# Will this change to a Trainium2 kernel pass its check?

The kernel runs 3 model parts in a row (swinl, fnetl, tinyllama) on the 8 cores of one Trainium2 chip. It is written with Tile and Bass and kept as a source tree under src/, which a build step joins into one file. The check builds it, runs it in the instruction-level simulator with the race detector on, and compares the outputs with a reference. The source before the change passes.

## The change

~~~diff
--- a/src/common/arena.py
+++ b/src/common/arena.py
@@ -8,7 +8,7 @@
     "w_mlp2": 16384,
     "w_l3": 69632,
     "out": 18432,
-    "x2": 17760,
+    "x2": 20576,
 }
 class Arena:
     def __init__(self, nc):
--- a/src/fnetl/tokens.py
+++ b/src/fnetl/tokens.py
@@ -28,33 +28,42 @@
     for h in range(8):
         inst = nc.tensor.matmul(k.arena.bank(bank)[:, :128], lhsT=window(k, h), rhs=t["red2"][:, a, 128 * h : 128 * h + 128], start=False, stop=h == 7, skip_group_check=True)
     k.at[f"v_{name}"] = k.pe.mark(inst)
-def normalize(k, name, a, bank, i, out):
+def normalize(k, *tiles):
     nc, t = k.nc, k.t
-    v, stat = k.arena.bank(bank)[:, :128], k.arena.bank(bank)[:, 128:130]
-    st, mv = t["st3"][:, a, :], t["mv3"][:, a, :]
-    k.dve.wait(k.at[f"v_{name}"], k.at["gains"])
-    k.dve.then(nc.vector.bn_stats(out=st, in_=v))
-    k.dve.then(nc.vector.bn_aggr(out=mv[:, 0:2], in_=st))
-    m = k.dve.mark(nc.vector.scalar_tensor_tensor(out=mv[:, 1:2], in0=mv[:, 0:1], scalar=mv[:, 0:1], in1=mv[:, 1:2], op0=OP.mult, op1=OP.add))
-    k.pe.wait(m)
-    m = k.pe.mark(nc.tensor.matmul(stat, lhsT=t["mean8"][:], rhs=mv[:, 0:2], start=False, stop=True, skip_group_check=True))
-    k.dve.wait(m)
-    k.dve.then(nc.vector.tensor_copy(mv[:, 2:4], stat))
-    m = k.dve.mark(nc.vector.scalar_tensor_tensor(out=mv[:, 4:5], in0=mv[:, 2:3], scalar=mv[:, 2:3], in1=mv[:, 3:4], op0=OP.mult, op1=OP.subtract, reverse1=True))
-    rstd = norm.rsqrt(k, mv[:, 5:6], mv[:, 4:5], m)
-    m = k.dve.mark(nc.vector.scalar_tensor_tensor(out=t["t1"][:, a, :], in0=v, scalar=mv[:, 2:3], in1=t["gains"][:, i, :], op0=OP.subtract, op1=OP.mult))
-    k.give([m], bank)
-    k.dve.wait(m, rstd)
-    return k.dve.mark(nc.vector.scalar_tensor_tensor(out=out, in0=t["t1"][:, a, :], scalar=mv[:, 5:6], in1=t["gains"][:, i + 1, :], op0=OP.mult, op1=OP.add))
-def first(k, a, bank):
-    k.at[f"x1hi{a}"] = normalize(k, f"yf{a}", a, bank, 0, k.t["x1hi"][:, a, :])
+    v = {a: k.arena.bank(bank) for _, a, bank, _, _ in tiles}
+    mv = {a: t["mv3"][:, a, :] for a in v}
+    ready, rstd, done = {}, {}, []
+    for name, a, *_ in tiles:
+        k.dve.wait(k.at[f"v_{name}"], k.at["gains"])
+        k.dve.then(nc.vector.bn_stats(out=t["st3"][:, a, :], in_=v[a][:, :128]))
+        k.dve.then(nc.vector.bn_aggr(out=mv[a][:, 0:2], in_=t["st3"][:, a, :]))
+        ready[a] = k.dve.mark(nc.vector.scalar_tensor_tensor(out=mv[a][:, 1:2], in0=mv[a][:, 0:1], scalar=mv[a][:, 0:1], in1=mv[a][:, 1:2], op0=OP.mult, op1=OP.add))
+    for a in v:
+        k.pe.wait(ready[a])
+        ready[a] = k.pe.mark(nc.tensor.matmul(v[a][:, 128:130], lhsT=t["mean8"][:], rhs=mv[a][:, 0:2], start=False, stop=True, skip_group_check=True))
+    for a in v:
+        k.dve.wait(ready[a])
+        k.dve.then(nc.vector.tensor_copy(mv[a][:, 2:4], v[a][:, 128:130]))
+        m = k.dve.mark(nc.vector.scalar_tensor_tensor(out=mv[a][:, 4:5], in0=mv[a][:, 2:3], scalar=mv[a][:, 2:3], in1=mv[a][:, 3:4], op0=OP.mult, op1=OP.subtract, reverse1=True))
+        rstd[a] = norm.rsqrt(k, mv[a][:, 5:6], mv[a][:, 4:5], m)
+    for _, a, bank, i, _ in tiles:
+        m = k.dve.mark(nc.vector.scalar_tensor_tensor(out=t["t1"][:, a, :], in0=v[a][:, :128], scalar=mv[a][:, 2:3], in1=t["gains"][:, i, :], op0=OP.subtract, op1=OP.mult))
+        k.give([m], bank)
+    for _, a, _, i, out in tiles:
+        k.dve.wait(m, rstd[a])
+        done.append(k.dve.mark(nc.vector.scalar_tensor_tensor(out=out, in0=t["t1"][:, a, :], scalar=mv[a][:, 5:6], in1=t["gains"][:, i + 1, :], op0=OP.mult, op1=OP.add)))
+    return done
+def first(k, blocks, banks):
+    done = normalize(k, *((f"yf{a}", a, bank, 0, k.t["x1hi"][:, a, :]) for a, bank in zip(blocks, banks)))
+    k.at.update({f"x1hi{a}": m for a, m in zip(blocks, done)})
+def second(k, blocks, banks):
+    done = normalize(k, *((f"red2_{a}", a, bank, 2, k.t["y1o"][:, a, :]) for a, bank in zip(blocks, banks)))
+    k.at.update({f"y1o{a}": m for a, m in zip(blocks, done)})
 def low_part(k, a):
     nc, t = k.nc, k.t
     m = k.dve.mark(nc.vector.scalar_tensor_tensor(out=t["x1f"][:, a, :], in0=t["t1"][:, a, :], scalar=t["mv3"][:, a, 5:6], in1=t["gains"][:, 1, :], op0=OP.mult, op1=OP.add))
     k.dve.wait(m, k.at[f"x1hi{a}"])
     k.at[f"x1lo{a}"] = k.dve.mark(nc.vector.tensor_tensor(out=t["x1lo"][:, a, :], in0=t["x1f"][:, a, :], in1=t["x1hi"][:, a, :], op=OP.subtract))
-def second(k, a, bank):
-    k.at[f"y1o{a}"] = normalize(k, f"red2_{a}", a, bank, 2, k.t["y1o"][:, a, :])
 def send_transposed(k, name, src, a, ready, bank, lane):
     nc, t = k.nc, k.t
     k.take(bank)
--- a/src/schedule.py
+++ b/src/schedule.py
@@ -97,77 +97,85 @@
     fourier.begin(k)
     mlp.up(k, "d", (4, 5, 6))
 def fnetl(k):
-    t = k.t
+    t, both = k.t, (k.dve, k.act)
     for i in range(3):
         fourier.add(k, i)
+    warm(k, 2, 0, hot(k))
     fourier.send_rows(k)
     k.stream.until("w_up30", *(k.at[f"redc{i}_sent"] for i in range(3)))
     fourier.positions(k, 2, 1, 7, k.dve)
-    fourier.channels(k, 2, 0, (k.dve, k.act))
+    warm(k, 1, 0, hot(k))
+    fourier.channels(k, 2, 0, both)
     fourier.send(k, 2)
-    ln_mid.send(k, "e", k.at["h2dg"])
-    fourier.positions(k, 0, 2, 2, k.act)
-    fourier.channels(k, 0, 4, (k.act, k.act))
-    fourier.channels(k, 1, 0, (k.act, k.act))
+    fourier.positions(k, 0, 2, 2, k.dve)
     tokens.begin_first(k, 2, 6)
+    for a in range(2):
+        fourier.channels(k, a, (4, 0)[a], both)
+        fourier.send(k, a)
     tokens.add(k, "yf2", 2, 6)
-    tokens.first(k, 2, 6)
+    tokens.first(k, (2,), (6,))
     k.stream.until("w_gate1", k.at["yf2_sent"])
     tokens.send_transposed(k, "xT2", t["x1hi"][:, 2, :], 2, k.at["x1hi2"], 7, k.dve)
-    for a in range(2):
-        fourier.send(k, a)
-    k.stream.until("w_up31", k.at["xT2_sent"])
+    mlp.critical_rows(k, 4)
     tokens.low_part(k, 2)
-    mlp.critical_rows(k, 2)
-    mlp.down(k, "d", (4, 0), (k.act, k.act))
-    fnetl_mlp.up(k, 2, 3, (3, 7, 2, 6))
-    fnetl_mlp.down(k, 2, 2, 4, (k.dve, k.act))
-    fnetl_mlp.send(k, 2)
-    k.stream.until("w_up32", k.at["red2_2_sent"])
     for a in range(2):
         tokens.begin_first(k, a, 2 + a)
+    mlp.down(k, "d", 0, 0, (k.act, k.act))
+    for a in range(2):
         tokens.add(k, f"yf{a}", a, 2 + a)
-        tokens.first(k, a, 2 + a)
-        tokens.send_transposed(k, f"xT{a}", t["x1hi"][:, a, :], a, k.at[f"x1hi{a}"], 7, k.dve)
+    tokens.first(k, (0, 1), (2, 3))
+    mlp.down(k, "d", 1, 4, (k.act, k.act))
+    k.stream.until("w_up31", k.at["xT2_sent"])
+    for a in range(2):
+        tokens.send_transposed(k, f"xT{a}", t["x1hi"][:, a, :], a, k.at[f"x1hi{a}"], (7, 6)[a], k.dve)
         tokens.low_part(k, a)
-    mlp.up(k, "e", (4, 5, 0))
+    fnetl_mlp.up(k, 2, 3, (2, 3, 0, 1))
+    fnetl_mlp.down(k, 2, 2, 4, both)
+    fnetl_mlp.send(k, 2)
+    k.stream.until("w_gate2", k.at["red2_2_sent"])
     tokens.begin_second(k, 2, 6)
+    fnetl_mlp.up(k, 0, 2, (2, 3))
     tokens.add(k, "red2_2", 2, 6)
-    tokens.second(k, 2, 6)
+    tokens.second(k, (2,), (6,))
     tokens.send_transposed(k, "z", t["y1o"][:, 2, :], 2, k.at["y1o2"], 7, k.dve)
     inputs.scale(k, 6)
-    tokens.send_rows(k, 2)
+    mlp.down(k, "d", 2, 0, (k.act, k.act))
     for i in range(3):
         mlp.send(k, "d", i)
-    k.stream.until("w_up33", k.at["z_sent"])
-    mlp.down(k, "e", (4, 0), (k.act, k.act))
-    for i in range(2):
-        mlp.send(k, "e", i)
-    k.pool.wait(k.at["v_yf1"], k.at["y0c1"])
-    down.pad(k)
+    for a in range(2):
+        fnetl_mlp.down(k, a, 0, (4, 2)[a], (k.act, k.act))
+        fnetl_mlp.send(k, a)
 def tinyllama(k):
     inputs.transposed(k)
-    fnetl_mlp.up(k, 0, 2, (2, 3))
+    ln_mid.send(k, "e", k.at["z"])
+    tokens.send_rows(k, 2)
+    k.stream.until("w_up33", k.at["z_sent"])
+    gate_up.matmuls(k, range(8))
+    mlp.up(k, "e", (6, 7, 2))
+    gate_up.matmuls(k, range(8, 12))
+    for i in range(2):
+        mlp.down(k, "e", i, (6, 2)[i], (k.act, k.act))
+        mlp.send(k, "e", i)
+    k.stream.until("w_dn3_3", *(k.at[f"rede{i}_sent"] for i in range(2)))
+    mlp.finish(k, "d", 6, ((32, 64), (64, 80)), k.at["y0c0"], k.at["y0c1"])
     for a in range(2):
-        fnetl_mlp.down(k, a, 0, (6, 2)[a], (k.act, k.act))
-        fnetl_mlp.send(k, a)
-    k.stream.until("w_dn3_3", *(k.at[f"rede{i}_sent"] for i in range(2)))
-    gate_up.matmuls(k, 0, {})
+        tokens.begin_second(k, a, 2 + a)
+        tokens.add(k, f"red2_{a}", a, 2 + a)
+    tokens.second(k, (0, 1), (2, 3))
+    gate_up.matmuls(k, range(12, 16), (0,))
     gate_up.silu(k, 0)
-    mlp.finish(k, "d", 2, ((32, 64), (64, 80)), k.at["y0c0"], k.at["y0c1"])
-    mlp.send_rows(k, "y0ng", 32, k.at["y0d1"])
-    gate_up.matmuls(k, 1, {3: lambda: mlp.finish(k, "e", 2, ((0, 32),)), 6: lambda: gate_up.transpose(k, 0)})
-    mlp.send_last_rows(k, k.at["y0e1"])
+    for a in range(2):
+        tokens.send_rows(k, a)
+    mlp.finish(k, "e", 6, ((0, 32),))
+    mlp.send_rows(k, k.at["y0d1"], k.at["y0e1"])
+    k.pool.wait(k.at["y0c1"])
+    down.pad(k)
+    gate_up.matmuls(k, range(12, 16), (1,))
     gate_up.silu(k, 1)
+    gate_up.transpose(k, 0)
     down.first_half(k)
-    for a in range(2):
-        tokens.begin_second(k, a, 4 + a)
-        tokens.add(k, f"red2_{a}", a, 4 + a)
     gate_up.transpose(k, 1)
     down.second_half(k)
-    for a in range(2):
-        tokens.second(k, a, 4 + a)
-        tokens.send_rows(k, a)
     k.rank_act = k.nc.scalar.partition_id()
     down.finish(k)
 
--- a/src/stores.py
+++ b/src/stores.py
@@ -1,5 +1,5 @@
 ARRIVALS = {
-    "y0g": ("y0ng", "y0ng_own", "y0e"),
+    "y0g": ("y0ng", "y0ng_own"),
     "y1g": ("y1g0", "y1g1", "y1g2"),
     **{f"y2g{n}": (f"y2_{n}",) for n in range(4)},
 }
--- a/src/swinl/mlp.py
+++ b/src/swinl/mlp.py
@@ -28,21 +28,19 @@
     src = out.rearrange("p (r a b) -> p r a b", a=blocks, b=16)
     k.at[f"hid{batch}{m}"] = k.act.mark(k.nc.scalar.activation(dst, src, ACT.Gelu_apprx_tanh, bias=col(k, "b_up", m)))
     k.give([k.at[f"hid{batch}{m}"]], bank)
-def down(k, batch, banks, lanes):
+def down(k, batch, i, b0, lanes):
     nc, t = k.nc, k.t
     k.pe.wait(k.at["w_dn1"], *(k.at[f"hid{batch}{m}"] for m in range(HIDDEN_TILES)))
-    lo, hi = BATCHES[batch]
-    for i in range(hi - lo):
-        done, b0 = [], banks[i % len(banks)]
-        k.take(b0, b0 + 1)
-        for n, lane in enumerate(lanes):
-            out = k.arena.bank(b0 + n)[:, :384]
-            for m in range(HIDDEN_TILES):
-                inst = nc.tensor.matmul(out, lhsT=t["hid" + batch][:, m, i, :], rhs=t["w_dn1"][:, m, 384 * n : 384 * n + 384], start=m == 0, stop=m == 2)
-            lane.wait(k.pe.mark(inst))
-            done.append(copy(k, lane, t["part" + batch][:, i, 384 * n : 384 * n + 384], out))
-            k.give([done[n]], b0 + n)
-        k.at[f"part{batch}{i}"] = done
+    k.take(b0, b0 + 1)
+    done = []
+    for n, lane in enumerate(lanes):
+        out = k.arena.bank(b0 + n)[:, :384]
+        for m in range(HIDDEN_TILES):
+            inst = nc.tensor.matmul(out, lhsT=t["hid" + batch][:, m, i, :], rhs=t["w_dn1"][:, m, 384 * n : 384 * n + 384], start=m == 0, stop=m == 2)
+        lane.wait(k.pe.mark(inst))
+        done.append(copy(k, lane, t["part" + batch][:, i, 384 * n : 384 * n + 384], out))
+        k.give([done[n]], b0 + n)
+    k.at[f"part{batch}{i}"] = done
 def down_channels(k, banks):
     nc, t = k.nc, k.t
     k.pe.wait(k.at["w_dn1"], *(k.at[f"hidc{m}"] for m in range(HIDDEN_TILES)))
@@ -92,8 +90,6 @@
         k.act.wait(k.pe.mark(inst))
         k.at[f"y0c{n}"] = copy(k, k.act, t["y0"][64:128, 384 * n : 384 * n + 384], out[64:128, :])
         k.give([k.at[f"y0c{n}"]], b0 + n)
-def send_rows(k, name, lo, *after):
-    to_rank0(k, name, lambda r: [(k.t["y0g"][lo:128, r, :], k.t["y0"][lo:128, :])], *after)
-def send_last_rows(k, *after):
-    k.exchange.send("y0e", k.t["y0g"][:32], k.t["y0"][:32, :], *after, repeat="R p c -> S p R c")
+def send_rows(k, *after):
+    to_rank0(k, "y0ng", lambda r: [(k.t["y0g"][:, r, :], k.t["y0"][:])], *after)
 
--- a/src/tinyllama/gate_up.py
+++ b/src/tinyllama/gate_up.py
@@ -2,22 +2,25 @@
 from src.tinyllama.config import CHUNKS
 from src.tinyllama.inputs import ORDER
 BANKS = ((0, 1), (4, 5))
-def matmuls(k, c, between):
+def matmuls(k, tiles, chunks=(0, 1)):
     nc, t = k.nc, k.t
-    lo, hi = CHUNKS[c]
-    k.take(*BANKS[c])
-    for i, kt in enumerate(ORDER):
+    for c in chunks:
+        if tiles[0] == 0:
+            k.take(*BANKS[c])
+    for i in tiles:
+        kt = ORDER[i]
         k.pe.wait(k.at[f"hT3_{kt}"], k.at[f"w_gate{kt // 4}"], k.at[f"w_up3{kt // 4}"])
-        for b, w in zip(BANKS[c], ("w_gate", "w_up3")):
-            inst = nc.tensor.matmul(k.arena.bank(b)[:, : hi - lo], lhsT=t["hT3"][:, kt, :], rhs=t[w][:, kt, lo:hi], start=i == 0, stop=i == 15)
-        if i in between:
-            between[i]()
-    k.at[f"gu{c}"] = k.pe.mark(inst)
+        for c in chunks:
+            lo, hi = CHUNKS[c]
+            for b, w in zip(BANKS[c], ("w_gate", "w_up3")):
+                inst = nc.tensor.matmul(k.arena.bank(b)[:, : hi - lo], lhsT=t["hT3"][:, kt, :], rhs=t[w][:, kt, lo:hi], start=i == 0, stop=i == 15)
+            if i == 15:
+                k.at[f"gu{c}"] = k.pe.mark(inst)
 def silu(k, c):
     nc, t = k.nc, k.t
     lo, hi = CHUNKS[c]
     g, u = (k.arena.bank(b)[:, : hi - lo] for b in BANKS[c])
-    th, gated = t["th"][:, lo:hi], t["gated"][:, : hi - lo]
+    th, gated = t["th"][:, lo:hi], t["gated"][:, lo:hi]
     k.act.wait(k.at[f"gu{c}"], k.at["rms"])
     k.dve.wait(k.act.mark(nc.scalar.activation(th, g, ACT.Tanh, scale=t["rms"][:, 0:1])), k.at["rms"])
     k.dve.then(nc.vector.scalar_tensor_tensor(out=gated, in0=th, scalar=1.0, in1=g, op0=OP.add, op1=OP.mult))
--- a/src/tinyllama/plan.py
+++ b/src/tinyllama/plan.py
@@ -16,7 +16,7 @@
     ("hidT3", "w_in", 4608, [128, 6, 128], BF16),
     ("part3", "w_in", 6912, [128, 2048], BF16),
     ("y2", "w_in", 21248, [128, 512], BF16),
-    ("gated", "w_in", 22272, [128, 384], F32),
+    ("gated", "x2", 17760, [128, 704], F32),
     *((f"y2g{n}", "x2", 7680 + 1024 * n, [128, 512], BF16) for n in range(4)),
 ]
 
~~~

## Review

Nothing has been printed yet besides the change itself. The change enlarges x2 to 20576 bytes, moves gated into x2, merges the row sends into y0ng and reorders the schedule. The first matter is the order of instructions before the change. What does src/schedule.py emit in lines 1 to 80, and which stream and warm calls precede the changed part?

~~~text
$ cat -n src/schedule.py | sed -n '1,80p'
1	from src import stores
2	from src.common import consts
3	from src.common.kernel import Kernel
4	from src.common.types import ACT
5	from src.common.warm import warm
6	from src.fnetl import config as fnetl_config
7	from src.fnetl import fourier
8	from src.fnetl import loads as fnetl_loads
9	from src.fnetl import mlp as fnetl_mlp
10	from src.fnetl import plan as fnetl_plan
11	from src.fnetl import tables, tokens
12	from src.swinl import attention, ln_in, ln_mid
13	from src.swinl import loads as swinl_loads
14	from src.swinl import mix, mlp, oproj
15	from src.swinl import plan as swinl_plan
16	from src.tinyllama import down, gate_up, inputs
17	from src.tinyllama import loads as tiny_loads
18	from src.tinyllama import plan as tiny_plan
19	def run(tc, ins, outs):
20	    k = Kernel(tc, ins)
21	    for plan in (consts.PLAN, swinl_plan.PLAN, fnetl_plan.PLAN, tiny_plan.PLAN):
22	        k.put(plan)
23	    done = {}
24	    with tc.tile_critical(name="stack", done=done):
25	        start(k)
26	        swinl(k)
27	        fnetl(k)
28	        tinyllama(k)
29	        k.close(done, stores.arrivals(k))
30	    stores.run(k, outs)
31	def hot(k):
32	    return k.t["w_up1"][:].rearrange("p k c -> p (k c)")[:, :512]
33	def start(k):
34	    nc, t = k.nc, k.t
35	    for loads in (
36	        swinl_loads.stream(k),
37	        fnetl_loads.stream_tables(k),
38	        swinl_loads.stream_later(k),
39	        fnetl_loads.stream(k),
40	        tiny_loads.stream_gate_up(k),
41	        tiny_loads.stream_down(k),
42	    ):
43	        k.stream.add(loads)
44	    nc.scalar.preload_act_table(ACT.Exp)
45	    swinl_loads.small(k)
46	    k.stream.until("w_k1")
47	    swinl_loads.tables(k, k.sp_side, 1, 2)
48	    k.stream.until("w_o")
49	    k.rank = nc.sync.partition_id()
50	    swinl_loads.small_late(k)
51	    fnetl_loads.small(k)
52	    tiny_loads.small(k)
53	    k.stream.until("w_dn1")
54	    fnetl_loads.channels(k, "cos_d", k.sp_side, k.rank)
55	    consts.first(k)
56	    k.pe.wait(k.at["ident"])
57	    warm(k, 46, 7, t["ident"], 128)
58	    ln_in.normalize(k)
59	    ln_in.columns(k)
60	    warm(k, 8, 7, t["ident"], 128)
61	    consts.reversal(k)
62	    k.at["v_ones"] = k.pool.mark(nc.gpsimd.memset(t["v"][:, :, :, 32:33], 1.0))
63	    nc.gpsimd.remote_dma_hostgen_rebase()
64	    ln_in.transposed(k)
65	    consts.windows(k)
66	    k.exchange.send("x_got", t["x_got"][:], t["xw"][:], k.at["x0"], k.at["x1"], k.at["w_v2"], rearrange="R (S b) h f -> S (R b) h f")
67	    consts.small(k, fnetl_config.EPS)
68	    fnetl_loads.channels(k, "sin_d", k.pool_side, nc.gpsimd.partition_id())
69	def swinl(k):
70	    nc = k.nc
71	    attention.run(k)
72	    nc.scalar.preload_act_table(ACT.Gelu_apprx_tanh)
73	    k.stream.until("w_dn2", k.at["mix_got2_sent"])
74	    tables.transpose(k, (2, 3, 6))
75	    oproj.begin(k)
76	    tables.spread(k, 7)
77	    consts.mean8(k, 2)
78	    inputs.gain(k, 3)
79	    mix.transpose(k, 0, 4)
80	    ln_in.more_columns(k)
~~~

The change raises x2 from 17760 to 20576 bytes in src/common/arena.py. How are regions placed, how is the total checked, and how are banks handed out?

~~~text
$ cat -n src/common/arena.py | sed -n '1,37p'
1	from src.common.types import F32
2	ZONES = {
3	    "const": 7680,
4	    "w_in": 24576,
5	    "w_o": 9216,
6	    "w_mlp1": 9216,
7	    "w_dft": 32768,
8	    "w_mlp2": 16384,
9	    "w_l3": 69632,
10	    "out": 18432,
11	    "x2": 17760,
12	}
13	class Arena:
14	    def __init__(self, nc):
15	        self.nc, at, self.base = nc, 0, {}
16	        total = sum(ZONES.values())
17	        self.slab = nc.alloc_sbuf_tensor("arena_slab", [128, total // 4], F32)
18	        start = nc.sbuf_base - total
19	        for zone, size in ZONES.items():
20	            self.base[zone] = start + at
21	            at += size
22	        self.psum = nc.alloc_psum_tensor("arena_psum", [128, 8 * 512], F32)
23	        self.span = {}
24	    def put(self, name, zone, offset, shape, dtype):
25	        size = 4 if dtype == F32 else 2
26	        for n in shape[1:]:
27	            size *= n
28	        assert offset % 32 == 0 and offset + size <= ZONES[zone], (name, offset, size)
29	        t = self.nc.alloc_sbuf_tensor_at(name, list(shape), dtype, offset=self.base[zone] + offset)
30	        self.span[name] = self.base[zone] + offset, self.base[zone] + offset + size
31	        return t
32	    def aliases(self, name):
33	        lo, hi = self.span[name]
34	        return [n for n, (a, b) in self.span.items() if n != name and a < hi and lo < b]
35	    def bank(self, b, n=1, dtype=F32):
36	        ap = self.psum[:, b * 512 : (b + n) * 512]
37	        return ap if dtype == F32 else ap.bitcast(dtype)
~~~

The changed code relies on take, give and at. How do take and give in src/common/kernel.py record the bank releases, and on which engine does take wait?

~~~text
$ cat -n src/common/kernel.py | sed -n '1,38p'
1	from src.common.arena import Arena
2	from src.common.exchange import Exchange
3	from src.common.lanes import Lane
4	from src.common.stream import Side, Stream
5	class Kernel:
6	    def __init__(self, tc, ins):
7	        self.tc, self.nc, self.ins = tc, tc.nc, ins
8	        nc = tc.nc
9	        self.pe, self.act, self.dve = Lane(tc, nc.tensor, "pe"), Lane(tc, nc.scalar, "act"), Lane(tc, nc.vector, "dve")
10	        self.pool, self.sp = Lane(tc, nc.gpsimd, "pool"), Lane(tc, nc.sync, "sp")
11	        self.arena = Arena(nc)
12	        self.t, self.at, self.sent = {}, {}, []
13	        self.bank_free = {b: () for b in range(8)}
14	        self.stream, self.exchange = Stream(self), Exchange(self)
15	        self.act_side, self.pool_side, self.sp_side = Side(self, self.act, "aside"), Side(self, self.pool, "pside"), Side(self, self.sp, "sside")
16	    def put(self, plan):
17	        for name, zone, offset, shape, dtype in plan:
18	            self.t[name] = self.arena.put(name, zone, offset, shape, dtype)
19	    def take(self, *banks):
20	        for b in banks:
21	            self.pe.wait(*self.bank_free[b])
22	    def give(self, marks, *banks):
23	        for b in banks:
24	            self.bank_free[b] = tuple(marks)
25	    def close(self, done, early):
26	        for sem, n in self.sent:
27	            self.pool.wait((sem, n))
28	        self.pool.mark(self.nc.gpsimd.memset(self.t["tiny"][:, 2:3], 0.0))
29	        early = dict(early)
30	        for name in list(early):
31	            for other in self.arena.aliases(name):
32	                early.setdefault(other, early[name])
33	        rest = [self.arena.psum[:]] + [t[:] for n, t in self.t.items() if n not in early]
34	        for lane in (self.pe, self.act, self.dve, self.pool):
35	            done[lane.sem, lane.n] = list(rest)
36	        for name, marks in early.items():
37	            for sem, n in marks:
38	                done.setdefault((sem, n), []).append(self.t[name][:])
~~~

src/common/arena.py sums the zones to the slab, and take waits on pe only for the marks recorded by the last give. The slab grows to 208480 bytes as the sum of the zones with x2 at 20576, and the sum is not yet measured against capacity. Which capacity per partition do the pages in docs/ state?

~~~text
$ grep -rnE '(per partition|each partition|SBUF).{0,60}(KiB|KB|bytes|MiB)|(KiB|KB) .{0,30}(per partition|each partition)' docs
(library or docs, not printed)
~~~

docs/trainium-docs/memories/01-sbuf.md gives 224 KiB per partition for this chip, against a slab of 208480 bytes. Placement inside x2 must also be settled, because gated moves there at offset 17760 with 704 F32 columns. Which tiles does src/tinyllama/plan.py put in each zone, and at which offsets?

~~~text
$ cat -n src/tinyllama/plan.py | sed -n '1,21p'
1	from src.common.types import BF16, F32
2	PLAN = [
3	    ("w_gate", "w_l3", 0, [128, 16, 704], BF16),
4	    ("w_up3", "w_l3", 22528, [128, 16, 704], BF16),
5	    ("w_dn3", "w_l3", 45056, [128, 6, 2048], BF16),
6	    ("g_rows", "const", 7168, [16, 128], BF16),
7	    ("g_col", "const", 7424, [128, 16], F32),
8	    ("ms", "const", 7488, [128, 8], F32),
9	    ("rms_own", "w_dft", 32320, [128, 2], F32),
10	    ("rms", "w_dft", 32352, [128, 2], F32),
11	    ("square", "w_dft", 32384, [128, 128], BF16),
12	    ("hT3", "w_dft", 0, [128, 16, 128], BF16),
13	    ("th", "w_dft", 4096, [128, 704], F32),
14	    ("hid3", "w_dft", 6912, [128, 704], BF16),
15	    ("red3", "w_in", 0, [96, 2048], BF16),
16	    ("hidT3", "w_in", 4608, [128, 6, 128], BF16),
17	    ("part3", "w_in", 6912, [128, 2048], BF16),
18	    ("y2", "w_in", 21248, [128, 512], BF16),
19	    ("gated", "w_in", 22272, [128, 384], F32),
20	    *((f"y2g{n}", "x2", 7680 + 1024 * n, [128, 512], BF16) for n in range(4)),
21	]
~~~

gated ends at 17760 + 704 * 4 = 20576, the new zone size. Which tiles does src/fnetl/plan.py put in x2 and w_in?

~~~text
$ cat -n src/fnetl/plan.py | sed -n '1,31p'
1	from src.common.types import BF16, F32
2	PLAN = [
3	    ("cs", "w_dft", 0, [128, 2, 1024], BF16),
4	    ("tT", "w_dft", 4096, [128, 3, 2, 384], BF16),
5	    ("t_rows", "w_dft", 8704, [128, 2, 3, 384], BF16),
6	    ("rows2", "w_l3", 33280, [1, 4, 1024], BF16),
7	    ("w_up2", "w_mlp2", 0, [128, 8, 512], BF16),
8	    ("w_dn2", "w_mlp2", 8192, [128, 4, 1024], BF16),
9	    ("gains", "x2", 13824, [128, 4, 128], BF16),
10	    ("b_dn2", "x2", 14848, [1, 1024], BF16),
11	    ("wone", "x2", 17152, [1, 256], BF16),
12	    ("b_up2b", "const", 5280, [128, 4], BF16),
13	    ("b_up2", "const", 5312, [128, 4], F32),
14	    ("x1o", "w_dft", 30528, [128, 3, 96], BF16),
15	    ("xs", "w_dft", 29184, [128, 3, 128], BF16),
16	    ("pq", "w_dft", 27648, [128, 2, 384], BF16),
17	    ("xrow", "x2", 7680, [16, 3, 8, 128], BF16),
18	    ("part2", "w_o", 0, [128, 3, 1024], BF16),
19	    ("red2", "w_dft", 13312, [128, 3, 1024], BF16),
20	    ("x1hi", "w_o", 6144, [128, 3, 128], BF16),
21	    ("x1lo", "w_o", 6912, [128, 3, 128], BF16),
22	    ("y1o", "w_o", 7680, [128, 3, 128], BF16),
23	    ("st3", "w_dft", 32128, [128, 3, 6], F32),
24	    ("mv3", "w_dft", 32224, [128, 3, 8], F32),
25	    ("x1f", "w_in", 19200, [128, 3, 128], F32),
26	    ("hid2", "w_dft", 8704, [128, 4, 3, 128], BF16),
27	    ("t1", "w_dft", 11776, [128, 3, 128], F32),
28	    ("xTo", "w_dft", 31104, [128, 3, 128], BF16),
29	    ("xT", "w_dft", 19456, [128, 3, 8, 128], BF16),
30	    ("y1g", "out", 12288, [128, 3, 1024], BF16),
31	]
~~~

The order in which banks are handed over in the token part depends on code the diff shows in part. The old src/fnetl/tokens.py is needed whole. What do begin_first, add, begin_second, send_transposed and send_rows wait for and take?

~~~text
$ cat -n src/fnetl/tokens.py | sed -n '1,70p'
1	from src.common import norm
2	from src.common.lanes import copy
3	from src.common.types import BF16, OP
4	def window(k, h, name="wsel"):
5	    return k.t[name][:, 128 - 16 * h : 256 - 16 * h]
6	def eps(k, bank):
7	    k.nc.tensor.matmul(k.arena.bank(bank)[:, 128:130], lhsT=k.t["ones_f"][:], rhs=k.t["eps_row"][:, :2], start=False, stop=False, skip_group_check=True)
8	def begin_first(k, a, bank):
9	    nc, t = k.nc, k.t
10	    k.take(bank)
11	    k.pe.wait(k.at["xrow"], k.at["consts"], k.at["mean8"])
12	    x = t["xrow"][:, a].rearrange("b r (j c) -> b j r c", c=16)
13	    for h in range(8):
14	        nc.tensor.matmul(k.arena.bank(bank)[:, :128], lhsT=window(k, h)[:16], rhs=x[:, h], start=h == 0, stop=False, skip_group_check=True)
15	def begin_second(k, a, bank):
16	    nc, t = k.nc, k.t
17	    k.take(bank)
18	    k.pe.wait(k.at[f"x1hi{a}"], k.at[f"x1lo{a}"], k.at["rows2"])
19	    v = k.arena.bank(bank)[:, :128]
20	    for h in range(8):
21	        nc.tensor.matmul(v, lhsT=window(k, h, "wone"), rhs=t["b_dn2"][:, 128 * h : 128 * h + 128], start=h == 0, stop=False, skip_group_check=True)
22	    for name in ("x1hi", "x1lo"):
23	        nc.tensor.matmul(v, lhsT=t["ident"][:], rhs=t[name][:, a, :], start=False, stop=False, skip_group_check=True)
24	def add(k, name, a, bank):
25	    nc, t = k.nc, k.t
26	    eps(k, bank)
27	    k.pe.wait(k.at[name])
28	    for h in range(8):
29	        inst = nc.tensor.matmul(k.arena.bank(bank)[:, :128], lhsT=window(k, h), rhs=t["red2"][:, a, 128 * h : 128 * h + 128], start=False, stop=h == 7, skip_group_check=True)
30	    k.at[f"v_{name}"] = k.pe.mark(inst)
31	def normalize(k, name, a, bank, i, out):
32	    nc, t = k.nc, k.t
33	    v, stat = k.arena.bank(bank)[:, :128], k.arena.bank(bank)[:, 128:130]
34	    st, mv = t["st3"][:, a, :], t["mv3"][:, a, :]
35	    k.dve.wait(k.at[f"v_{name}"], k.at["gains"])
36	    k.dve.then(nc.vector.bn_stats(out=st, in_=v))
37	    k.dve.then(nc.vector.bn_aggr(out=mv[:, 0:2], in_=st))
38	    m = k.dve.mark(nc.vector.scalar_tensor_tensor(out=mv[:, 1:2], in0=mv[:, 0:1], scalar=mv[:, 0:1], in1=mv[:, 1:2], op0=OP.mult, op1=OP.add))
39	    k.pe.wait(m)
40	    m = k.pe.mark(nc.tensor.matmul(stat, lhsT=t["mean8"][:], rhs=mv[:, 0:2], start=False, stop=True, skip_group_check=True))
41	    k.dve.wait(m)
42	    k.dve.then(nc.vector.tensor_copy(mv[:, 2:4], stat))
43	    m = k.dve.mark(nc.vector.scalar_tensor_tensor(out=mv[:, 4:5], in0=mv[:, 2:3], scalar=mv[:, 2:3], in1=mv[:, 3:4], op0=OP.mult, op1=OP.subtract, reverse1=True))
44	    rstd = norm.rsqrt(k, mv[:, 5:6], mv[:, 4:5], m)
45	    m = k.dve.mark(nc.vector.scalar_tensor_tensor(out=t["t1"][:, a, :], in0=v, scalar=mv[:, 2:3], in1=t["gains"][:, i, :], op0=OP.subtract, op1=OP.mult))
46	    k.give([m], bank)
47	    k.dve.wait(m, rstd)
48	    return k.dve.mark(nc.vector.scalar_tensor_tensor(out=out, in0=t["t1"][:, a, :], scalar=mv[:, 5:6], in1=t["gains"][:, i + 1, :], op0=OP.mult, op1=OP.add))
49	def first(k, a, bank):
50	    k.at[f"x1hi{a}"] = normalize(k, f"yf{a}", a, bank, 0, k.t["x1hi"][:, a, :])
51	def low_part(k, a):
52	    nc, t = k.nc, k.t
53	    m = k.dve.mark(nc.vector.scalar_tensor_tensor(out=t["x1f"][:, a, :], in0=t["t1"][:, a, :], scalar=t["mv3"][:, a, 5:6], in1=t["gains"][:, 1, :], op0=OP.mult, op1=OP.add))
54	    k.dve.wait(m, k.at[f"x1hi{a}"])
55	    k.at[f"x1lo{a}"] = k.dve.mark(nc.vector.tensor_tensor(out=t["x1lo"][:, a, :], in0=t["x1f"][:, a, :], in1=t["x1hi"][:, a, :], op=OP.subtract))
56	def second(k, a, bank):
57	    k.at[f"y1o{a}"] = normalize(k, f"red2_{a}", a, bank, 2, k.t["y1o"][:, a, :])
58	def send_transposed(k, name, src, a, ready, bank, lane):
59	    nc, t = k.nc, k.t
60	    k.take(bank)
61	    k.pe.wait(ready)
62	    pt = k.arena.bank(bank, dtype=BF16)[:, :128]
63	    m = k.pe.mark(nc.tensor.transpose(pt, src, t["ident"][:]))
64	    lane.wait(m)
65	    done = copy(k, lane, t["xTo"][:, a, :], pt)
66	    k.give([done], bank)
67	    k.exchange.send(name, t["xT"][:, a], t["xTo"][:, a, :], done, repeat="R p f -> S p R f")
68	def send_rows(k, a, *after):
69	    dst = k.t["y1g"][:, a, :].rearrange("p (h c) -> p h c", h=8)
70	    k.exchange.send(f"y1g{a}", dst, k.t["y1o"][:, a, :], k.at[f"y1o{a}"], *after, repeat="R (h b) c -> S (R b) h c", sizes={"h": 8})
~~~

The Swin MLP is the part where down is split per block and the last rows are sent together. What do up, send and finish in src/swinl/mlp.py wait for, and which tiles do they write?

~~~text
$ cat -n src/swinl/mlp.py | sed -n '1,80p'
1	from src.common.gather import to_rank0
2	from src.common.lanes import copy
3	from src.common.types import ACT, OP
4	from src.swinl.config import BATCHES, HIDDEN_TILES
5	from src.swinl.ln_in import col
6	def up(k, batch, banks):
7	    nc, t = k.nc, k.t
8	    lo, hi = BATCHES[batch]
9	    blocks, arrivals = hi - lo, k.at[f"h2{batch}g"]
10	    w = t["w_up1"][:].rearrange("p k (c m) -> p k m c", m=HIDDEN_TILES)
11	    k.pe.wait(k.at["w_up1"])
12	    step = 6 // len(arrivals)
13	    outs, last = [], {}
14	    for i, arrived in enumerate(arrivals):
15	        for m in range(HIDDEN_TILES):
16	            if i == 0:
17	                k.take(banks[m])
18	                outs.append(k.arena.bank(banks[m])[:, : 128 * blocks])
19	            k.pe.wait(arrived)
20	            for kt in range(step * i, step * i + step):
21	                last[m] = nc.tensor.matmul(outs[m], lhsT=w[:, kt, m, :], rhs=t[f"h2{batch}g"][:, :, kt, :], start=kt == 0, stop=kt == 5)
22	            if i == len(arrivals) - 1:
23	                gelu(k, batch, m, outs[m], k.pe.mark(last[m]), banks[m])
24	def gelu(k, batch, m, out, ready, bank):
25	    blocks = BATCHES[batch][1] - BATCHES[batch][0]
26	    k.act.wait(ready)
27	    dst = k.t["hid" + batch][:, m].rearrange("p a (r b) -> p r a b", b=16)
28	    src = out.rearrange("p (r a b) -> p r a b", a=blocks, b=16)
29	    k.at[f"hid{batch}{m}"] = k.act.mark(k.nc.scalar.activation(dst, src, ACT.Gelu_apprx_tanh, bias=col(k, "b_up", m)))
30	    k.give([k.at[f"hid{batch}{m}"]], bank)
31	def down(k, batch, banks, lanes):
32	    nc, t = k.nc, k.t
33	    k.pe.wait(k.at["w_dn1"], *(k.at[f"hid{batch}{m}"] for m in range(HIDDEN_TILES)))
34	    lo, hi = BATCHES[batch]
35	    for i in range(hi - lo):
36	        done, b0 = [], banks[i % len(banks)]
37	        k.take(b0, b0 + 1)
38	        for n, lane in enumerate(lanes):
39	            out = k.arena.bank(b0 + n)[:, :384]
40	            for m in range(HIDDEN_TILES):
41	                inst = nc.tensor.matmul(out, lhsT=t["hid" + batch][:, m, i, :], rhs=t["w_dn1"][:, m, 384 * n : 384 * n + 384], start=m == 0, stop=m == 2)
42	            lane.wait(k.pe.mark(inst))
43	            done.append(copy(k, lane, t["part" + batch][:, i, 384 * n : 384 * n + 384], out))
44	            k.give([done[n]], b0 + n)
45	        k.at[f"part{batch}{i}"] = done
46	def down_channels(k, banks):
47	    nc, t = k.nc, k.t
48	    k.pe.wait(k.at["w_dn1"], *(k.at[f"hidc{m}"] for m in range(HIDDEN_TILES)))
49	    done = []
50	    for j in range(6):
51	        b = banks[j % len(banks)]
52	        k.take(b)
53	        out = k.arena.bank(b)[:, :384]
54	        for m in range(HIDDEN_TILES):
55	            inst = nc.tensor.matmul(out, lhsT=t["w_dn1"][:, m, 128 * j : 128 * j + 128], rhs=t["hidc"][:, m].rearrange("p a r -> p (a r)"), start=m == 0, stop=m == 2)
56	        lane = (k.dve, k.act)[j % 2]
57	        lane.wait(k.pe.mark(inst))
58	        done.append(copy(k, lane, t["partc"][:, j, :], out))
59	        k.give(done[-1:], b)
60	        if j % 2:
61	            dst, src = (t[name][:, j - 1 : j + 1, :].rearrange("p k r -> p (k r)") for name in ("redc", "partc"))
62	            k.exchange.send(f"redc{j // 2}", dst, src, done[-2:], rearrange="R (S b) f -> S (R b) f")
63	def send(k, batch, i, *after):
64	    dst, src = (k.t[name + batch][:, i, :] for name in ("red", "part"))
65	    k.exchange.send(f"red{batch}{i}", dst, src, k.at[f"part{batch}{i}"], *after, rearrange="R (S b) f -> S (R b) f")
66	def finish(k, batch, b0, rows, *after):
67	    nc, t = k.nc, k.t
68	    lo, hi = BATCHES[batch]
69	    k.take(b0, b0 + 1)
70	    for n in range(2):
71	        c, out = slice(384 * n, 384 * n + 384), k.arena.bank(b0 + n)[:, :384]
72	        nc.tensor.matmul(out, lhsT=t["ones"][:], rhs=t["b_dn1"][:, c], start=True, stop=False)
73	        for g in range(lo, hi):
74	            k.pe.wait(k.at[f"red{batch}{g - lo}"])
75	            at = 128 - 16 * g
76	            inst = nc.tensor.matmul(out, lhsT=t["wsel"][:, at : at + 128], rhs=t["red" + batch][:, g - lo, c], start=False, stop=g == hi - 1)
77	        k.dve.wait(k.pe.mark(inst), k.at["x1s1"], *after)
78	        for r0, r1 in rows:
79	            done = k.dve.mark(nc.vector.tensor_tensor(out=t["y0"][r0:r1, c], in0=out[r0:r1, :], in1=t["x1"][r0:r1, c], op=OP.add))
80	        k.give([done], b0 + n)
~~~

The change also drops the wait on v_yf1 and moves the pad. What does pad write in src/tinyllama/down.py, and which banks do first_half, second_half and finish use?

~~~text
$ cat -n src/tinyllama/down.py | sed -n '1,46p'
1	from src.common.lanes import copy
2	from src.common.types import OP
3	from src.tinyllama.config import HID_TILES
4	BANKS = (6, 7, 0, 1)
5	SUM = 4
6	def part(k, n, tiles):
7	    nc, t = k.nc, k.t
8	    for m in tiles:
9	        w = 64 if m == HID_TILES - 1 else 128
10	        inst = nc.tensor.matmul(k.arena.bank(BANKS[n]), lhsT=t["hidT3"][:w, m, :], rhs=t["w_dn3"][:w, m, 512 * n : 512 * n + 512], start=m == 0, stop=m == HID_TILES - 1)
11	    return inst
12	def first_half(k):
13	    k.take(*BANKS)
14	    k.pe.wait(k.at["hidT3_0"], k.at["w_dn3_0"], k.at["w_dn3_1"])
15	    for n in range(4):
16	        part(k, n, range(3))
17	def second_half(k):
18	    t = k.t
19	    k.pe.wait(k.at["hidT3_1"], *(k.at[f"w_dn3_{i}"] for i in range(4)))
20	    for n in range(4):
21	        m = k.pe.mark(part(k, n, range(3, HID_TILES)))
22	        lane, c = (k.dve, k.act)[n % 2], slice(512 * n, 512 * n + 512)
23	        lane.wait(m, *(k.at[f"redd{i}_sent"] for i in range(3)))
24	        bank = k.arena.bank(BANKS[n])
25	        done = copy(k, lane, t["part3"][:, c], bank)
26	        k.give([done], BANKS[n])
27	        k.exchange.send(f"red3_{n}", t["red3"][:, c], t["part3"][32:, c], done, rearrange="R (S b) f -> S (R b) f")
28	def pad(k):
29	    for n in range(4):
30	        k.at["y2g_zero"] = k.pool.mark(k.nc.gpsimd.memset(k.t[f"y2g{n}"][:32, :], 0.0))
31	def finish(k):
32	    nc, t = k.nc, k.t
33	    k.take(SUM)
34	    y = k.arena.bank(SUM)
35	    for n in range(4):
36	        k.pe.wait(k.at[f"red3_{n}"])
37	        rows = slice(32 * n, 32 * n + 32)
38	        m = k.pe.mark(nc.tensor.matmul(y[rows, :], lhsT=t["wsel12"][:], rhs=t["red3"][:, 512 * n : 512 * n + 512], start=True, stop=True, skip_group_check=True))
39	        lane = (k.dve, k.act)[n % 2]
40	        lane.wait(m)
41	        done = copy(k, lane, t["y2"][rows, :], y[rows, :])
42	        k.exchange.send(f"y2g_{n}", t[f"y2g{n}"][32:, :], t["y2"][32 * n : 32 * n + 12, :], done, repeat="R b f -> S (R b) f")
43	    for n in range(4):
44	        got, z = t[f"y2g{n}"][:], t["y1g"][:, 2, 512 * (n % 2) : 512 * (n % 2) + 512]
45	        k.dve.wait(k.at[f"y2g_{n}"], k.at["y2g_zero"], k.at["y1g2"])
46	        k.at[f"y2_{n}"] = k.dve.mark(nc.vector.tensor_tensor(out=got, in0=got, in1=z, op=OP.add))
~~~

The merged row send depends on to_rank0. Which engine, offsets and semaphores does src/common/gather.py use?

~~~text
$ cat -n src/common/gather.py | sed -n '1,26p'
1	from concourse.libnrt import ArmIdentity
2	from concourse.replica_groups import CoreAddress, get_dma_mask_from_physical, logical_to_physical_core_id
3	def route(arm):
4	    phys = logical_to_physical_core_id(arm.logical - arm.logical % 8, arm.node_id_4)
5	    to = CoreAddress.from_physical(phys)
6	    return to.pnc, to.rid, get_dma_mask_from_physical(arm.pa.phys, phys)
7	def to_rank0(k, name, pieces, *after):
8	    got, sent = k.tc.alloc_semaphore(f"{name}_got", fresh=True), k.tc.alloc_semaphore(f"{name}_sent")
9	    n, g = len(pieces(0)), k.nc.gpsimd
10	    chip = [ArmIdentity(i, n=512) for i in range(8)]
11	    total = n * sum(route(arm)[2].bit_count() for arm in chip if arm.logical % 8)
12	    k.pool.wait(*after)
13	    for arm in g.switch_core_id():
14	        rank = arm.logical % 8
15	        engines = 0
16	        if rank:
17	            pid, rid, mask = route(arm)
18	            engines = mask.bit_count()
19	            for dst, src in pieces(rank):
20	                g.remote_dma(dst, src, remote_sem=got, local_sem=sent, pid=pid, routing_id=rid, dma_engine_mask=mask)
21	            g.sem_inc(got, total)
22	        if engines < 16:
23	            g.sem_inc(sent, n * (16 - engines))
24	    k.at[name] = got, total
25	    k.sent.append((sent, 16 * n))
26	    k.at[name + "_own"] = k.pool_side.load(pieces(0))
~~~

to_rank0 waits on the pool for its marks, raises got by a total over the seven senders, and loads its own piece through pool_side. y0g now rests on y0ng and y0ng_own alone. The end of src/swinl/mlp.py was not in the lines read, and critical_rows moves from banks 2 and 3 to banks 4 and 5. What does critical_rows in lines 80 to 98 take, read and wait for, and which y0 rows does it write?

~~~text
$ cat -n src/swinl/mlp.py | sed -n '80,98p'
80	        k.give([done], b0 + n)
81	        k.at[f"y0{batch}{n}"] = done
82	def critical_rows(k, b0):
83	    nc, t = k.nc, k.t
84	    k.take(b0, b0 + 1)
85	    k.pe.wait(k.at["xrow"], k.at["consts"])
86	    for n in range(2):
87	        out = k.arena.bank(b0 + n)[:, :384]
88	        for a in range(3):
89	            at = 128 - 16 * (5 + a)
90	            x = t["xrow"][:, a].rearrange("b r (j c) -> b j r c", c=16)[:, 3 * n : 3 * n + 3]
91	            inst = nc.tensor.matmul(out, lhsT=t["wsel"][:16, at : at + 128], rhs=x, start=a == 0, stop=a == 2)
92	        k.act.wait(k.pe.mark(inst))
93	        k.at[f"y0c{n}"] = copy(k, k.act, t["y0"][64:128, 384 * n : 384 * n + 384], out[64:128, :])
94	        k.give([k.at[f"y0c{n}"]], b0 + n)
95	def send_rows(k, name, lo, *after):
96	    to_rank0(k, name, lambda r: [(k.t["y0g"][lo:128, r, :], k.t["y0"][lo:128, :])], *after)
97	def send_last_rows(k, *after):
98	    k.exchange.send("y0e", k.t["y0g"][:32], k.t["y0"][:32, :], *after, repeat="R p c -> S p R c")
~~~

critical_rows reads xrow on pe. The capacity remains to be closed. Does docs/ state a part of the 224 KiB that allocators may not use?

~~~text
$ grep -rnE '(reserve[sd]?|usable|sbuf_top|unavailable|headroom|dynamic DMA|scratch).{0,80}(KiB|KB|bytes|SBUF)|(KiB|bytes|SBUF).{0,60}(reserved|usable)' docs/trainium-docs
(library or docs, not printed)
~~~

docs/trainium-docs/memories/01-sbuf.md line 288 gives about 207.87 KiB usable, against 208480 / 1024 = 203.59 KiB of slab, so capacity closes for the slab. Does the check on the changed kernel agree with the answer passes?

## Verdict

1. The change reorders schedule.py, interleaves two normalizations, gives gated its own x2 bytes and merges the y0 sends.
2. Memory: gated lies at 17760 to 17760 + 704 * 4 = 20576, past the other x2 tiles listed. The slab is 208480 bytes, 203.59 KiB, under the documented 207.87 KiB. The old transpose(0) inside matmuls 1 ordered hid3_0 before the reuse of gated; separate columns replace that.
3. pad: y2g rows lie over xrow. The lost v_yf1 wait is covered because the pool first waits for y0e1 in to_rank0, and pe issues finish e after every scheduled begin_first and critical_rows.
4. Banks: 0, 1, 4, 5 stay open from matmuls(range(8)) to silu. In between, the schedule uses 6, 7, 2 and 3, each through take after a give.
5. y0ng: dve waited for y0c0 and y0c1 in finish d, so y0e1 covers all rows.
6. Waits name marks issued earlier in one common program, so a cycle is unlikely. A limit on 128-row remote_dma, the weightiest risk, is open; likely none.

Forecast: passes.

## The check

~~~text
tile_stack_swinl_fnetl_tinyllama.py: 37 modules, 1507 lines
Relative error of output 0 in the simulator: 4.290e-03
Relative error of output 1 in the simulator: 5.459e-03
Relative error of output 2 in the simulator: 6.912e-03
1 passed
~~~

## What the pass rests on

The result agrees: the check passed, with relative errors of 4.290e-03, 5.459e-03 and 6.912e-03. The separate gated columns are the new buffer choice that replaces an order. Does docs/ say whether the race detector reports a read and a later write on one engine that no semaphore orders?

~~~text
$ grep -rnE '(same.engine|one engine|in.order|program order|WAR|write.after.read|pipelin).{0,140}(race|RaceCondition|semaphore|wait)|(race detector|RaceCondition).{0,160}(same|engine|WAR|order)' docs
(library or docs, not printed)
~~~

The docs search is paired with a search of src, because the patch needs exact lines. The silu function now slices gated by lo and hi. Which lines of src/ name gated or hid3_ after the change?

~~~text
$ grep -rnE 'gated|hid3_' src
src/tinyllama/plan.py:19:    ("gated", "x2", 17760, [128, 704], F32),
src/tinyllama/gate_up.py:23:    th, gated = t["th"][:, lo:hi], t["gated"][:, lo:hi]
src/tinyllama/gate_up.py:26:    k.dve.then(nc.vector.scalar_tensor_tensor(out=gated, in0=th, scalar=1.0, in1=g, op0=OP.add, op1=OP.mult))
src/tinyllama/gate_up.py:27:    k.at[f"hid3_{c}"] = k.dve.mark(nc.vector.scalar_tensor_tensor(out=t["hid3"][:, lo:hi], in0=u, scalar=t["rms"][:, 1:2], in1=gated, op0=OP.mult, op1=OP.mult))
src/tinyllama/gate_up.py:28:    k.give([k.at[f"hid3_{c}"]], *BANKS[c])
src/tinyllama/gate_up.py:34:    k.pe.wait(k.at[f"hid3_{c}"])
~~~

The docs lines found did not settle a write after a read on one engine. gated is named only in silu and plan.py. Does lib/ state how its race detector treats accesses of one engine?

~~~text
$ grep -rnE '(race|Race).{0,120}(same engine|same-engine|one engine|WAR|in-order|program order)|(same engine|same-engine|WAR\b|program order).{0,120}(race|Race)' lib/concourse
(library or docs, not printed)
~~~

The search in lib/ gave one unrelated line in tile_autobufs.py, so the rule for one engine stays unseen. In src/tinyllama/gate_up.py line 23 separates the two chunks by lo and hi. Does the check fail when both chunks share the first columns of gated again, with the schedule unchanged?

Separate gated columns stand in for a lost order. Before the change, gate_up.transpose for chunk 0 ran on pe inside the matmuls of chunk 1, so gu1 implied hid3_0. Now both silu calls come before that transpose, and the scheduled lines between them give dve no wait on hid3_0. With shared columns, line 26 for chunk 1 overwrites bytes that line 27 for chunk 0 reads as in1. The race detector should likely report this write after read on dve as a RaceCondition.

~~~diff
--- a/src/tinyllama/gate_up.py
+++ b/src/tinyllama/gate_up.py
@@ -20,7 +20,7 @@
     nc, t = k.nc, k.t
     lo, hi = CHUNKS[c]
     g, u = (k.arena.bank(b)[:, : hi - lo] for b in BANKS[c])
-    th, gated = t["th"][:, lo:hi], t["gated"][:, lo:hi]
+    th, gated = t["th"][:, lo:hi], t["gated"][:, : hi - lo]
     k.act.wait(k.at[f"gu{c}"], k.at["rms"])
     k.dve.wait(k.act.mark(nc.scalar.activation(th, g, ACT.Tanh, scale=t["rms"][:, 0:1])), k.at["rms"])
     k.dve.then(nc.vector.scalar_tensor_tensor(out=gated, in0=th, scalar=1.0, in1=g, op0=OP.add, op1=OP.mult))
~~~

The build likely succeeds and the simulator likely stops with a RaceCondition on gated, between the read of line 27 for chunk 0 and the write of line 26 for chunk 1.

~~~text
tile_stack_swinl_fnetl_tinyllama.py: 37 modules, 1507 lines
E   concourse.bass_interp.WorkerRaceCondition: Worker process crashed during simulation: 1 (exit code 1), 2 (exit code 1), 3 (exit code 1), 4 (exit code 1), 5 (exit code 1), 6 (exit code 1), 7 (exit code 1), 8 (exit code 1)
E   Worker 1 raised bass_rust.RaceCondition: Single-core race (core 0)
E   WRITE(timed_kernel/gated_201) without proper synchronization with prior op READ(timed_kernel/gated_201) which is DVE instruction #144, but this WRITE is only synchronized with DVE instructions through #143.
E   Prior Instruction I-1993 : DVE TensorScalarPtr wait:S[dve_lane]>=142 out=[dt.bfloat16@timed_kernel/hid3_196_set:[[704, 128], [1, 384]]] in=[dt.float32@arena_psum_set+512:[[4096, 128], [1, 384]], dt.float32@timed_kernel/rms_192_set+1:[[2, 128], [1, 1]], dt.float32@timed_kernel/gated_201_set:[[704, 128], [1, 384]]] op0=AluOpType.mult reverse0=False op1=AluOpType.mult reverse1=False apply_transpose=False is_tensor_scalar_addr=False is_scalar_tensor_tensor=True is_tensor_tensor_scan=False negate_second_output=False  update:S[dve_lane]++1 layer=timed_kernel
E   Current Instruction I-3757 : DVE TensorScalarPtr wait:S[act_lane]>=93 out=[dt.float32@timed_kernel/gated_201_set:[[704, 128], [1, 320]]] in=[dt.float32@timed_kernel/th_195_set+384:[[704, 128], [1, 320]], 1, dt.float32@arena_psum_set+2048:[[4096, 128], [1, 320]]] op0=AluOpType.add reverse0=False op1=AluOpType.mult reverse1=False apply_transpose=False is_tensor_scalar_addr=False is_scalar_tensor_tensor=True is_tensor_tensor_scan=False negate_second_output=False  update:S[dve_lane]++1 layer=timed_kernel
E   Prior READ AP: PhysicalAccessPattern(ap=[[704, 128], [1, 384]], offset=0, dtype=dt.float32, dynamic_ap_info=None, memref='timed_kernel/gated_201', memsetref='timed_kernel/gated_201_set', shape_register=None, bass_ap=None)
E   Current WRITE AP: PhysicalAccessPattern(ap=[[704, 128], [1, 320]], offset=0, dtype=dt.float32, dynamic_ap_info=None, memref='timed_kernel/gated_201', memsetref='timed_kernel/gated_201_set', shape_register=None, bass_ap=None)
E   Shadow view of prior READ:1595
E   Shadow view of current WRITE:1658
E   Prior Instruction Traceback:
E     File "test_sim_stack_swinl_fnetl_tinyllama.py", line 1161, in test_tile_stack_swinl_fnetl_tinyllama
E       _rtest()
E     File "test_sim_stack_swinl_fnetl_tinyllama.py", line 867, in test_tile_stack_swinl_fnetl_tinyllama
E       _ret = tile_stack_swinl_fnetl_tinyllama_kernel(tc, ins, outs)
E     File "src/main.py:6, in tile_stack_swinl_fnetl_tinyllama_kernel
E       schedule__run(tc, ins, outs)
E     File "src/schedule.py:28, in schedule__run
E       schedule__tinyllama(k)
E     File "src/schedule.py:166, in schedule__tinyllama
E       tinyllama_gate_up__silu(k, 0)
E     File "src/tinyllama/gate_up.py:27, in tinyllama_gate_up__silu
E       k.at[f"hid3_{c}"] = k.dve.mark(nc.vector.scalar_tensor_tensor(out=t["hid3"][:, lo:hi], in0=u, scalar=t["rms"][:, 1:2], in1=gated, op0=common_types__OP.mult, op1=common_types__OP.mult))
E   Current Instruction Traceback:
E     File "test_sim_stack_swinl_fnetl_tinyllama.py", line 1161, in test_tile_stack_swinl_fnetl_tinyllama
E       _rtest()
E     File "test_sim_stack_swinl_fnetl_tinyllama.py", line 867, in test_tile_stack_swinl_fnetl_tinyllama
E       _ret = tile_stack_swinl_fnetl_tinyllama_kernel(tc, ins, outs)
E     File "src/main.py:6, in tile_stack_swinl_fnetl_tinyllama_kernel
E       schedule__run(tc, ins, outs)
E     File "src/schedule.py:28, in schedule__run
E       schedule__tinyllama(k)
E     File "src/schedule.py:174, in schedule__tinyllama
E       tinyllama_gate_up__silu(k, 1)
E     File "src/tinyllama/gate_up.py:26, in tinyllama_gate_up__silu
E       k.dve.then(nc.vector.scalar_tensor_tensor(out=gated, in0=th, scalar=1.0, in1=g, op0=common_types__OP.add, op1=common_types__OP.mult))
E   caused by RuntimeError: in instruction I-3757: OpDebugInfo(OpDebugInfoData { op_name: None, tensorizer_id: None, filename: Some("tile_stack_swinl_fnetl_tinyllama.py"), lineno: Some(1237), bass_funcname: Some("tinyllama_gate_up__silu"), kernel_name: Some("test_tile_stack_swinl_fnetl_tinyllama:timed_kernel"), 
E   (The other workers' errors are in this exception's `raised`, and on stderr.)
1 failed
~~~

## Why

In src/tinyllama/gate_up.py, silu writes gated for both chunks, before the change into the same first columns. Inside the matmuls of chunk 1, finish e took banks that finish d gave after silu for chunk 0, and transpose for chunk 0 followed; so pe had waited past hid3_0 before gu1, which act awaited for the tanh that dve awaited. Now finish d comes before both silu calls, transpose after them, and gated has separate columns per chunk. The changed kernel passed. With shared columns restored it failed with RaceCondition: dve instruction #144 read gated for chunk 0, and the chunk 1 write was synchronized only through #143. The runs do not isolate the other reordered waits.

Shared gated columns held where pe waited past hid3_0 ahead of gu1; without that wait, separate columns held and shared ones failed.

Read before the verdict: src/schedule.py:1-80, src/common/arena.py:1-37, src/common/kernel.py:1-38, src/tinyllama/plan.py:1-21, src/fnetl/plan.py:1-31, src/fnetl/tokens.py:1-70, src/swinl/mlp.py:1-80, src/tinyllama/down.py:1-46, src/common/gather.py:1-26, src/swinl/mlp.py:80-98.
